# Will this change to a Trainium2 kernel pass its check?

The kernel runs 3 model parts in a row (vith, minicpm2, bitnet) on the 8 cores of one Trainium2 chip. It is written with Tile and Bass and kept as a source tree under src/, which a build step joins into one file. The check builds it, runs it in the instruction-level simulator with the race detector on, and compares the outputs with a reference. The source before the change passes.

## The change

~~~diff
--- a/src/bitnet/norm_in.py
+++ b/src/bitnet/norm_in.py
@@ -5,7 +5,7 @@
 from src.common.dims import BF16, CORES, OWN, P
 from src.common.exchange import box, gather_tiles, scatter
 def run(k):
-    x, h = k.scratch((P, c.TILES, OWN), BF16, "b_x", 1), k.buf("b_h")[:]
+    x, h = k.scratch((P, c.TILES, OWN), BF16, "pT", 3), k.buf("b_h")[:]
     y = k.buf("m_yA")[:, :, :OWN]
     k.nc.vector.tensor_copy(x[:, :n, :], y)
     k.nc.vector.tensor_copy(x[:, n:, :], y[:, : c.TILES - n, :])
--- a/src/bitnet/plan.py
+++ b/src/bitnet/plan.py
@@ -28,9 +28,9 @@
     a.buf("b_cs_row", (2, P), BF16, "start", "v_attn")
     a.buf("b_cs", (P, 2), F32, "start", "v_attn")
     a.buf("b_h", (P, c.TILES, OWN), BF16, "m_ffnB", "b_qkv")
-    a.buf("b_hT", (P, c.TILES, c.T), BF16, "b_qkv", "b_qkv")
+    a.buf("b_hT", (P, c.TILES, c.T), BF16, "m_ffnB", "b_qkv")
     a.buf("b_rows", (OWN, c.D), BF16, "m_ffnB", "b_attn")
-    a.buf("b_qkv", (c.T, Q_OWN + 2 * KV_OWN), BF16, "b_qkv", "b_attn")
+    a.buf("b_qkv", (c.T, Q_OWN + 2 * KV_OWN), BF16, "m_ffnB", "b_attn")
     a.buf("b_cols", (P, c.HEADS + 2 * KV, SEQ), BF16, "b_attn", "b_attn")
     a.buf("b_turned", (P, c.HEADS + KV, SEQ), BF16, "b_attn", "b_attn")
     a.buf("b_mix", (P, c.HEADS, SEQ), BF16, "b_attn", "b_out")
--- a/src/bitnet/rope.py
+++ b/src/bitnet/rope.py
@@ -14,7 +14,7 @@
     nc.tensor.transpose(ps, k.buf("b_cs_row")[:], k.buf("ident")[:2, :2])
     nc.vector.tensor_copy(cs[:], ps)
     nc.vector.tensor_scalar_mul(cs[HALF:, 1:2], cs[HALF:, 1:2], -1.0)
-    other = k.scratch((P, P), BF16, "b_rope_sin", 1)
+    other = k.scratch((P, P), BF16, "pT", 3)
     for h in range(2):
         here, there = slice(h * HALF, (h + 1) * HALF), slice((1 - h) * HALF, (2 - h) * HALF)
         nc.vector.tensor_scalar_mul(other[:, here], ident[:, there], cs[:, 1:2])
--- a/src/common/arena.py
+++ b/src/common/arena.py
@@ -1,7 +1,7 @@
 import random
 from dataclasses import dataclass
 from src.common.dims import P, size
-LIMIT = 185 * 1024
+LIMIT = 189 * 1024
 GRAIN = 64
 ORDERS = 200
 @dataclass
--- a/src/common/down.py
+++ b/src/common/down.py
@@ -7,7 +7,7 @@
         acc = k.bank("mm", (P, PAIR, tokens))
         for m in range(PAIR):
             cols = slice((a + m) * P, (a + m + 1) * P)
-            accumulate(k.nc, acc[:, m, :], [(w[: cfg.FF_P, f, cols], hid[: cfg.FF_P, f, :]) for f in range(cfg.FF_TILES)])
+            k.latest = accumulate(k.nc, acc[:, m, :], [(w[: cfg.FF_P, f, cols], hid[: cfg.FF_P, f, :]) for f in range(cfg.FF_TILES)])
         out = part[:, :, a : a + PAIR, :].rearrange("p s m t -> p m s t")
         k.copy(out, acc.rearrange("p m (s t) -> p m s t", s=CORES))
         yield
--- a/src/common/groups.py
+++ b/src/common/groups.py
@@ -19,6 +19,8 @@
         return range(self.first, self.first + self.chunks)
 A, B = Group("A", 0, 2), Group("B", 2, 2)
 GROUPS = (A, B)
+def group_of(t):
+    return next(g for g in GROUPS if t in g.range)
 def in_order(gathered, i, g):
     return gathered[:, :, i, :].rearrange("p r (t j) -> p t r j", t=g.chunks)
 def by_owner(gathered, i):
--- a/src/common/matmul.py
+++ b/src/common/matmul.py
@@ -1,7 +1,8 @@
 def accumulate(nc, out, pairs):
-    last = len(pairs) - 1
+    last, inst = len(pairs) - 1, None
     for i, (lhsT, rhs) in enumerate(pairs):
-        nc.tensor.matmul(out, lhsT=lhsT, rhs=rhs, start=i == 0, stop=i == last)
+        inst = nc.tensor.matmul(out, lhsT=lhsT, rhs=rhs, start=i == 0, stop=i == last)
+    return inst
 def fold(nc, out, ident, parts):
     accumulate(nc, out, [(ident, p) for p in parts])
 
--- a/src/common/softmax.py
+++ b/src/common/softmax.py
@@ -17,7 +17,7 @@
         k.nc.tensor.transpose(ps[:, b, :], it.p[:, b * P : (b + 1) * P], k.buf("ident")[:])
     it.pT = k.scratch((P, 4, P), BF16, "pT", 3)
     k.copy(it.pT[:, : it.blocks, :], ps)
-def attend(k, cfg, chunks, blocks_of, scores, values, out_of):
+def attend(k, cfg, chunks, blocks_of, scores, values, out_of, done):
     nc, heads, hd = k.nc, cfg.HEADS, cfg.HD
     items = [Item(t, h, blocks_of(t)) for t in chunks for h in range(heads)]
     totals, accs = {}, {}
@@ -43,5 +43,6 @@
                 inv = k.scratch((P, heads), F32, "sm_inv", 2)
                 nc.vector.reciprocal(inv[:], totals[it.t][:])
                 nc.vector.tensor_mul(out_of(it.t), acc, inv[:].unsqueeze(2).broadcast_to([P, heads, hd]))
+                done(it.t)
         yield
 
--- a/src/common/weave.py
+++ b/src/common/weave.py
@@ -1,10 +1,10 @@
-def run(*steps):
-    for s in steps:
+def run(*stages):
+    for s in stages:
         for _ in s:
             pass
-def chain(*parts):
-    for p in parts:
-        yield from p
+def chain(*stages):
+    for s in stages:
+        yield from s
 def call(f, *args):
     f(*args)
     yield
@@ -13,15 +13,18 @@
         if next(steps, "end") == "end":
             return
         yield
-def weave(main, *fillers):
-    left = [[after, every, iter(steps), True] for after, every, steps in fillers]
-    for n, _ in enumerate(main):
-        for f in left:
-            after, every, steps, alive = f
-            if alive and n + 1 >= after and (n + 1 - after) % every == 0:
-                f[3] = next(steps, "end") != "end"
+def weave(main, *script):
+    at = {}
+    for n, steps, count in script:
+        at.setdefault(n, []).append((steps, count))
+    n = 0
+    for n, _ in enumerate(main, 1):
+        for steps, count in at.pop(n, ()):
+            yield from limit(steps, count or 10**6)
         yield
-    for f in left:
-        if f[3]:
-            yield from f[2]
+    for n in sorted(at):
+        for steps, count in at[n]:
+            yield from limit(steps, count or 10**6)
+def spread(steps, first, every=1, times=100, count=1):
+    return [(first + i * every, steps, count) for i in range(times)]
 
--- a/src/minicpm2/attention.py
+++ b/src/minicpm2/attention.py
@@ -15,8 +15,9 @@
         nc.tensor.matmul(ps[:, here], lhsT=k.buf("ident")[:], rhs=k.buf("causal")[:], start=False, stop=True)
     def out_of(t):
         return mix[:, t - g.first, :].rearrange("p (h e) -> p h e", h=c.HEADS)
-    yield from softmax.attend(k, c, g.range, lambda t: t + 1, scores, lambda it, b: k.buf("m_v")[:, b, :], out_of)
-def send(k, g):
-    out = box(k, f"{g.name}1", CORES, c.COLS)[: g.mine]
-    scatter_mix(k, out, k.buf(f"m_mix{g.name}")[:])
+    def done(t):
+        if t == g.range[-1]:
+            out = box(k, f"{g.name}1", CORES, c.COLS)[: g.mine]
+            scatter_mix(k, out, mix[:])
+    yield from softmax.attend(k, c, g.range, lambda t: t + 1, scores, lambda it, b: k.buf("m_v")[:, b, :], out_of, done)
 
--- a/src/minicpm2/ffn.py
+++ b/src/minicpm2/ffn.py
@@ -10,13 +10,13 @@
         acc = k.bank("mm", (c.FF_P, 2, g.tokens))
         cols = slice(f * c.FF_P, (f + 1) * c.FF_P)
         for i, w in enumerate(("m_wg", "m_wu")):
-            accumulate(nc, acc[:, i, :], [(k.buf(w)[:, m, cols], by_owner(h, m)) for m in range(c.TILES)])
+            k.latest = accumulate(nc, acc[:, i, :], [(k.buf(w)[:, m, cols], by_owner(h, m)) for m in range(c.TILES)])
             yield
         gate, rise = acc[:, 0, :], acc[:, 1, :]
-        t = k.scratch((P, g.tokens), F32, "silu", 2)[: c.FF_P, :]
+        t = k.scratch((P, g.tokens), F32, "p", 3)[: c.FF_P, :]
         nc.scalar.activation(t, gate, ACT.Tanh, scale=0.5)
         nc.vector.scalar_tensor_tensor(t, t, 1.0, gate, ALU.add, ALU.mult)
-        k.latest = nc.vector.scalar_tensor_tensor(hid[:, f, :], t, 0.5, rise, ALU.mult, ALU.mult)
+        nc.vector.scalar_tensor_tensor(hid[:, f, :], t, 0.5, rise, ALU.mult, ALU.mult)
 def run(k, g):
     part = k.buf(f"m_part{g.name}")
     yield from up(k, g)
--- a/src/minicpm2/plan.py
+++ b/src/minicpm2/plan.py
@@ -26,7 +26,7 @@
     a.buf("m_wo", (P, c.TILES, c.D), BF16, "v_attn", "m_ffnA")
     a.buf("m_wg", (P, c.TILES, c.FF_TILES * c.FF_P), BF16, "v_ffnA", "m_ffnB")
     a.buf("m_wu", (P, c.TILES, c.FF_TILES * c.FF_P), BF16, "v_ffnA", "m_ffnB")
-    a.buf("m_wdown", (c.FF_P, c.FF_TILES, c.D), BF16, "v_ffnB", "m_ffnB")
+    a.buf("m_wdown", (c.FF_P, c.FF_TILES, c.D), BF16, "v_ffnA", "m_ffnB")
     a.buf("m_qA", (P, c.T), BF16, "m_qkvA", "m_qkvB")
     a.buf("m_qB", (c.HD, c.T), BF16, "m_qkvA", "m_qkvB")
     a.buf("m_kk", (P, c.T), BF16, "m_qkvA", "m_qkvB")
--- a/src/minicpm2/qkv.py
+++ b/src/minicpm2/qkv.py
@@ -9,9 +9,9 @@
     nc, w, hg, kk = k.nc, k.buf("m_wqkv"), box(k, f"{g.name}0", CORES, c.TILES, g.mine), k.buf("m_kk")
     acc = k.bank("mm", (P, 2, g.tokens))
     for i in (1, 0):
-        accumulate(nc, acc[:, i, :], [(w[:, m, i * P : (i + 1) * P], in_order(hg, m, g)) for m in range(c.TILES)])
+        k.latest = accumulate(nc, acc[:, i, :], [(w[:, m, i * P : (i + 1) * P], in_order(hg, m, g)) for m in range(c.TILES)])
         yield
-    raw = k.scratch((P, 2, g.tokens), BF16, "rope_raw", 1)
+    raw = k.scratch((P, 2, g.tokens), BF16, "pT", 3)
     nc.scalar.copy(raw[:], acc)
     yield from values(k, g)
     lo, hi, every = slice(0, c.HD), slice(c.HD, P), slice(0, P)
@@ -22,7 +22,7 @@
     nc, w, hg = k.nc, k.buf("m_wqkv"), box(k, f"{g.name}0", CORES, c.TILES, g.mine)
     acc = k.bank("mm", (c.HD, g.tokens))
     accumulate(nc, acc, [(w[:, m, Q + K :], in_order(hg, m, g)) for m in range(c.TILES)])
-    cols = k.scratch((c.HD, g.tokens), BF16, "v_cols", 1)
+    cols = k.scratch((c.HD, g.tokens), BF16, "pT", 3)
     nc.scalar.copy(cols[:], acc)
     yield
     ps = k.bank("tr", (P, g.chunks, c.HD), BF16)
--- a/src/minicpm2/rope.py
+++ b/src/minicpm2/rope.py
@@ -18,7 +18,7 @@
     nc.vector.tensor_scalar_mul(perm[:], perm[:], s[:, 0:1])
     yield
     for i in range(2):
-        four = k.scratch((P, CHUNKS, 4, TURNED), BF16, "rope_raw", 1)
+        four = k.scratch((P, CHUNKS, 4, TURNED), BF16, "pT", 3)
         nc.gpsimd.tensor_copy(four[:], rows[:, i, :, :].unsqueeze(2).broadcast_to([P, CHUNKS, 4, TURNED]))
         ps = k.bank("tr", (P, CHUNKS, P), BF16)
         for t in range(CHUNKS):
--- a/src/schedule.py
+++ b/src/schedule.py
@@ -11,7 +11,7 @@
 from src.common.exchange import Wire
 from src.common.groups import A, B
 from src.common.stream import Stream
-from src.common.weave import call, chain, limit, run, weave
+from src.common.weave import call, chain, run, spread, weave
 from src.minicpm2 import attention as m_attention
 from src.minicpm2 import ffn as m_ffn
 from src.minicpm2 import handover as m_handover
@@ -44,6 +44,7 @@
     minicpm2_to_bitnet(k, stream)
     bitnet(k, stream)
 def vith_start(k, stream):
+    pid = k.nc.gpsimd.partition_id()
     v_norm_in.load(k)
     v_norm_in.load_gains(k)
     stream.issue(v_plan.QKV_LOADS)
@@ -52,70 +53,61 @@
     consts.make(k)
     v_norm_in.normalize(k, 0)
     v_norm_in.normalize_on_act(k, 1)
+    v_norm_in.load_own_rows(k, pid)
     v_norm_in.prepare(k)
     v_norm_in.turn(k, A)
     v_norm_in.normalize(k, 2)
     vectors.turn(k)
     v_qkv.prepare(k)
     v_norm_in.normalize(k, 3)
-    run(v_qkv.run(k, A))
-    v_norm_in.turn(k, B)
-    run(v_qkv.run(k, B))
     stream.issue(v_plan.LOADS)
-    v_norm_in.load_own_rows(k)
     m_rope.load(k)
     b_rope.load(k)
     b_out_proj.load_gain(k)
+    run(v_qkv.run(k, A))
+    v_norm_in.turn(k, B)
+    small = chain(*(call(v_norm_in.turn_own_rows, k, g) for g in (A, B)), m_rope.make(k), call(b_rope.make, k))
+    run(weave(v_qkv.run(k, B), *spread(small, 2)))
 def vith_middle(k, stream):
     b_cache.load_keys(k, stream)
     stream.issue(m_plan.LOADS[:4])
-    run(v_attention.run(k, A))
-    v_attention.send(k, A)
-    small = chain(call(v_norm_in.turn_own_rows, k, A), call(v_norm_in.turn_own_rows, k, B), m_rope.make(k), call(b_rope.make, k))
-    run(weave(v_attention.run(k, B), (1, 1, small)))
-    v_attention.send(k, B)
+    run(v_attention.run(k))
+    keys = b_cache.turn_keys(k)
     run(v_out_proj.project(k, A))
-    keys = b_cache.turn_keys(k)
-    run(weave(v_out_proj.normalize(k, A), (1, 1, limit(keys, 4))))
+    run(weave(v_out_proj.normalize(k, A), *spread(keys, 1, times=3)))
     run(v_out_proj.project(k, B))
-    run(weave(v_out_proj.normalize(k, B), (1, 1, limit(keys, 4))))
+    run(weave(v_out_proj.normalize(k, B), *spread(keys, 1, times=3)))
     return keys
 def vith_to_minicpm2(k, stream, keys):
-    loads = chain(call(stream.issue, m_plan.LOADS[4:5], True), call(stream.issue, m_plan.LOADS[5:6], True))
-    run(weave(v_ffn.run(k, A), (1, 1, keys), (2, 2, loads)))
+    loads = [(2 + i, call(stream.issue, [load], True), 0) for i, load in enumerate(m_plan.LOADS[4:])]
+    run(weave(v_ffn.run(k, A), *spread(keys, 1, times=9), *loads))
     first = chain(call(v_handover.finish, k, A), m_norm_in.run(k, A))
-    run(weave(v_ffn.run(k, B), (6, 1, first), (6, 1, call(stream.issue, m_plan.LOADS[6:], True))))
-    run(m_qkv.heads(k, A))
-    second = chain(call(v_handover.finish, k, B), m_norm_in.run(k, B))
-    run(weave(m_attention.run(k, A), (4, 1, second)))
-    m_attention.send(k, A)
-    run(v_handover.rows(k, A))
+    run(weave(v_ffn.run(k, B), *spread(first, 5)))
+    qkv = chain(m_qkv.heads(k, A), call(v_handover.finish, k, B))
+    run(weave(qkv, (1, call(stream.issue, b_plan.LOADS[:3], True), 0)))
+    run(weave(m_attention.run(k, A), *spread(m_norm_in.run(k, B), 1), (3, v_handover.rows(k, A), 0)))
 def minicpm2_to_bitnet(k, stream):
-    run(m_qkv.heads(k, B))
-    stream.issue(b_plan.LOADS[:3], True)
+    run(weave(m_qkv.heads(k, B), (1, call(b_cache.load_values, k, stream), 0)))
     run(m_out_proj.project(k, A))
-    values = call(b_cache.load_values, k, stream)
-    run(weave(m_attention.run(k, B), (1, 1, m_out_proj.normalize(k, A)), (6, 1, values)))
-    m_attention.send(k, B)
-    run(v_handover.rows(k, B))
-    second = chain(m_out_proj.project(k, B), m_out_proj.normalize(k, B), call(stream.issue, b_plan.LOADS[4:5], True))
-    run(weave(m_ffn.run(k, A), (3, 1, second), (2, 1, call(stream.issue, b_plan.LOADS[3:4], True))))
-    v_handover.store(k)
-    first = chain(call(m_handover.finish, k, A), b_norm_in.run(k), m_handover.turn_rows(k, A), call(b_norm_in.send_rows, k))
-    run(weave(m_ffn.run(k, B), (6, 1, first)))
+    run(weave(m_attention.run(k, B), *spread(m_out_proj.normalize(k, A), 1), (6, v_handover.rows(k, B), 0)))
+    second = m_out_proj.normalize(k, B)
+    ffn = [(2, m_out_proj.project(k, B), 0), *spread(second, 3), (9, call(stream.issue, b_plan.LOADS[3:4], True), 0)]
+    ffn += [(10, call(v_handover.store, k), 0), (11, call(stream.issue, b_plan.LOADS[4:5], True), 0)]
+    run(weave(m_ffn.run(k, A), *ffn))
+    first = chain(call(m_handover.finish, k, A), b_norm_in.run(k))
+    ffn = [*spread(first, 5, times=4), (8, m_handover.turn_rows(k, A), 0), (9, call(b_norm_in.send_rows, k), 0)]
+    ffn += [(10, chain(call(b_norm_in.in_order, k), call(b_qkv.run, k), call(b_qkv.send, k)), 0)]
+    run(weave(m_ffn.run(k, B), *ffn))
 def bitnet(k, stream):
-    b_norm_in.in_order(k)
-    b_qkv.run(k)
-    b_qkv.send(k)
+    m_handover.send_rows(k, A)
     stream.issue(b_plan.LOADS[5:], True)
-    m_handover.send_rows(k, A)
     b_attention.run(k)
     b_attention.send(k)
-    b_plan.load_down(k, stream)
     m_handover.finish(k, B)
     run(m_handover.turn_rows(k, B))
     b_out_proj.project(k)
     b_out_proj.send(k)
+    b_plan.load_down(k, stream)
     m_handover.send_rows(k, B)
     m_handover.store(k, A)
     b_out_proj.normalize(k)
--- a/src/vith/attention.py
+++ b/src/vith/attention.py
@@ -1,17 +1,23 @@
 from src.common import softmax
 from src.common.dims import CHUNKS, CORES, P
 from src.common.exchange import box, scatter_mix
+from src.common.groups import group_of
 from src.vith.config import C as c
-def run(k, g):
-    v, mix = k.buf("v_v"), k.buf(f"v_mix{g.name}")
+def run(k):
+    v = k.buf("v_v")
     def scores(it, ps):
         q = k.buf("v_qT")[:, it.h, it.t * P : (it.t + 1) * P]
         k.nc.tensor.matmul(ps, lhsT=q, rhs=k.buf("v_kT")[:, it.h, :], start=True, stop=True)
     def values(it, b):
         return v[:, b, it.h * c.HD : (it.h + 1) * c.HD]
     def out_of(t):
-        return mix[:, t - g.first, :].rearrange("p (h e) -> p h e", h=c.HEADS)
-    yield from softmax.attend(k, c, g.range, lambda t: CHUNKS, scores, values, out_of)
+        g = group_of(t)
+        return k.buf(f"v_mix{g.name}")[:, t - g.first, :].rearrange("p (h e) -> p h e", h=c.HEADS)
+    def done(t):
+        g = group_of(t)
+        if t == g.range[-1]:
+            send(k, g)
+    yield from softmax.attend(k, c, range(CHUNKS), lambda t: CHUNKS, scores, values, out_of, done)
 def send(k, g):
     out = box(k, f"{g.name}1", CORES, c.COLS)[: g.mine]
     scatter_mix(k, out, k.buf(f"v_mix{g.name}")[:])
--- a/src/vith/ffn.py
+++ b/src/vith/ffn.py
@@ -9,8 +9,8 @@
     for f in range(c.FF_TILES):
         acc = k.bank("mm", (P, g.tokens))
         cols = slice(f * P, (f + 1) * P)
-        accumulate(nc, acc, [(k.buf("v_wup")[:, i, cols], by_owner(h, i)) for i in range(c.TILES)])
-        k.latest = nc.scalar.activation(hid[:, f, :], acc, ACT.Gelu_apprx_tanh, bias=vectors.col(k, "vith_b_up", f))
+        k.latest = accumulate(nc, acc, [(k.buf("v_wup")[:, i, cols], by_owner(h, i)) for i in range(c.TILES)])
+        nc.scalar.activation(hid[:, f, :], acc, ACT.Gelu_apprx_tanh, bias=vectors.col(k, "vith_b_up", f))
         yield
 def run(k, g):
     part = k.buf(f"v_part{g.name}")
--- a/src/vith/norm_in.py
+++ b/src/vith/norm_in.py
@@ -14,9 +14,8 @@
     burst(k, "gains", gb, [(gb[:, i, :], k.ins[n].rearrange("(p k) -> p k", p=P)) for i, n in enumerate(names)], k.nc.scalar)
 def load_bias(k):
     burst(k, "bias_v", k.buf("v_bv"), [(k.buf("v_bv")[:], k.ins["vith_b_v"].unsqueeze(0))], k.nc.sync)
-def load_own_rows(k):
+def load_own_rows(k, pid):
     pool = k.nc.gpsimd
-    pid = pool.partition_id()
     for g in GROUPS:
         xs = k.buf(f"v_xs{g.name}")
         for i, t in enumerate(g.range):
@@ -64,7 +63,7 @@
 def prepare(k):
     k.nc.vector.tensor_copy(k.buf("v_gb32")[:], k.buf("v_gb")[:])
 def turn_own_rows(k, g):
-    rows = k.scratch((P, c.TILES, g.mine), BF16, "own_cols", 1)
+    rows = k.scratch((P, c.TILES, g.mine), BF16, "pT", 3)
     transpose.to_columns(k, rows[:], k.buf(f"v_xs{g.name}")[:], c.TILES)
     bias = vectors.cols(k, "vith_b_o").unsqueeze(2).broadcast_to([P, c.TILES, g.mine])
     k.nc.gpsimd.tensor_add(k.buf(f"v_x{g.name}")[:], rows[:], bias)
~~~

## Review

The change moves scratch tags, buffer lifetimes, the arena limit, k.latest and the weave order. Which files make up the kernel, and how is the tree of sources laid out?

~~~text
$ wc -l src/*
    1 src/NAME
   80 src/bitnet/attention.py
   22 src/bitnet/cache.py
   13 src/bitnet/config.py
   39 src/bitnet/ffn.py
   24 src/bitnet/norm_in.py
   39 src/bitnet/out_proj.py
   50 src/bitnet/plan.py
   23 src/bitnet/qkv.py
   22 src/bitnet/rope.py
  206 src/build.py
   62 src/common/arena.py
   28 src/common/banks.py
   18 src/common/consts.py
   14 src/common/dims.py
   18 src/common/down.py
   54 src/common/exchange.py
   26 src/common/groups.py
   20 src/common/kernel.py
   19 src/common/layer.py
    6 src/common/matmul.py
   52 src/common/norms.py
    4 src/common/order.py
    9 src/common/output.py
   20 src/common/residual.py
   26 src/common/root.py
   46 src/common/softmax.py
   41 src/common/stream.py
   20 src/common/transpose.py
   32 src/common/vectors.py
   26 src/common/weave.py
   30 src/main.py
   21 src/minicpm2/attention.py
    4 src/minicpm2/config.py
   24 src/minicpm2/ffn.py
   14 src/minicpm2/handover.py
    8 src/minicpm2/norm_in.py
   11 src/minicpm2/out_proj.py
   45 src/minicpm2/plan.py
   31 src/minicpm2/qkv.py
   40 src/minicpm2/rope.py
  126 src/schedule.py
   17 src/vith/attention.py
    2 src/vith/config.py
   19 src/vith/ffn.py
   19 src/vith/handover.py
   70 src/vith/norm_in.py
   13 src/vith/out_proj.py
   54 src/vith/plan.py
   28 src/vith/qkv.py
 1636 total
~~~

The list shows 50 files, with schedule.py at 126 lines and arena.py at 62. In which order does src/schedule.py emit stages now, and what are the named stages?

~~~text
$ cat -n src/schedule.py | sed -n '20,99p'
20	from src.minicpm2 import plan as m_plan
21	from src.minicpm2 import qkv as m_qkv
22	from src.minicpm2 import rope as m_rope
23	from src.minicpm2.config import C as M
24	from src.vith import attention as v_attention
25	from src.vith import ffn as v_ffn
26	from src.vith import handover as v_handover
27	from src.vith import norm_in as v_norm_in
28	from src.vith import out_proj as v_out_proj
29	from src.vith import plan as v_plan
30	from src.vith import qkv as v_qkv
31	from src.vith.config import C as V
32	PHASES = [
33	    "start", "v_qkv", "v_attn", "v_out", "v_ffnA", "v_ffnB",
34	    "m_qkvA", "m_qkvB", "m_ffnA", "m_ffnA2", "m_ffnB", "b_qkv", "b_attn", "b_out", "b_ffn", "end",
35	]
36	DRAM = {"y0": (V.T, V.D), "y1": (M.T, M.D), "y2": (N.T, N.D)}
37	SENDS = 25
38	def program(k, stack):
39	    stream = Stream(k)
40	    vith_start(k, stream)
41	    k.wire = Wire(k, stack, SENDS, DRAM)
42	    keys = vith_middle(k, stream)
43	    vith_to_minicpm2(k, stream, keys)
44	    minicpm2_to_bitnet(k, stream)
45	    bitnet(k, stream)
46	def vith_start(k, stream):
47	    v_norm_in.load(k)
48	    v_norm_in.load_gains(k)
49	    stream.issue(v_plan.QKV_LOADS)
50	    v_norm_in.load_bias(k)
51	    vectors.load(k)
52	    consts.make(k)
53	    v_norm_in.normalize(k, 0)
54	    v_norm_in.normalize_on_act(k, 1)
55	    v_norm_in.prepare(k)
56	    v_norm_in.turn(k, A)
57	    v_norm_in.normalize(k, 2)
58	    vectors.turn(k)
59	    v_qkv.prepare(k)
60	    v_norm_in.normalize(k, 3)
61	    run(v_qkv.run(k, A))
62	    v_norm_in.turn(k, B)
63	    run(v_qkv.run(k, B))
64	    stream.issue(v_plan.LOADS)
65	    v_norm_in.load_own_rows(k)
66	    m_rope.load(k)
67	    b_rope.load(k)
68	    b_out_proj.load_gain(k)
69	def vith_middle(k, stream):
70	    b_cache.load_keys(k, stream)
71	    stream.issue(m_plan.LOADS[:4])
72	    run(v_attention.run(k, A))
73	    v_attention.send(k, A)
74	    small = chain(call(v_norm_in.turn_own_rows, k, A), call(v_norm_in.turn_own_rows, k, B), m_rope.make(k), call(b_rope.make, k))
75	    run(weave(v_attention.run(k, B), (1, 1, small)))
76	    v_attention.send(k, B)
77	    run(v_out_proj.project(k, A))
78	    keys = b_cache.turn_keys(k)
79	    run(weave(v_out_proj.normalize(k, A), (1, 1, limit(keys, 4))))
80	    run(v_out_proj.project(k, B))
81	    run(weave(v_out_proj.normalize(k, B), (1, 1, limit(keys, 4))))
82	    return keys
83	def vith_to_minicpm2(k, stream, keys):
84	    loads = chain(call(stream.issue, m_plan.LOADS[4:5], True), call(stream.issue, m_plan.LOADS[5:6], True))
85	    run(weave(v_ffn.run(k, A), (1, 1, keys), (2, 2, loads)))
86	    first = chain(call(v_handover.finish, k, A), m_norm_in.run(k, A))
87	    run(weave(v_ffn.run(k, B), (6, 1, first), (6, 1, call(stream.issue, m_plan.LOADS[6:], True))))
88	    run(m_qkv.heads(k, A))
89	    second = chain(call(v_handover.finish, k, B), m_norm_in.run(k, B))
90	    run(weave(m_attention.run(k, A), (4, 1, second)))
91	    m_attention.send(k, A)
92	    run(v_handover.rows(k, A))
93	def minicpm2_to_bitnet(k, stream):
94	    run(m_qkv.heads(k, B))
95	    stream.issue(b_plan.LOADS[:3], True)
96	    run(m_out_proj.project(k, A))
97	    values = call(b_cache.load_values, k, stream)
98	    run(weave(m_attention.run(k, B), (1, 1, m_out_proj.normalize(k, A)), (6, 1, values)))
99	    m_attention.send(k, B)
~~~

The file list gave arena.py 62 lines, and the change raises its LIMIT from 185 KiB to 189 KiB. How does the arena place buffers, and what does it check?

~~~text
$ cat -n src/common/arena.py | sed -n '1,62p'
1	import random
2	from dataclasses import dataclass
3	from src.common.dims import P, size
4	LIMIT = 185 * 1024
5	GRAIN = 64
6	ORDERS = 200
7	@dataclass
8	class Buffer:
9	    name: str
10	    shape: tuple
11	    dtype: object
12	    first: int
13	    last: int
14	    offset: int = -1
15	    @property
16	    def bytes(self):
17	        n = size(self.dtype)
18	        for d in self.shape[1:]:
19	            n *= d
20	        return -(-n // GRAIN) * GRAIN
21	    def meets(self, other):
22	        return self.first <= other.last and other.first <= self.last
23	def fit(order):
24	    done, offsets = [], {}
25	    for b in order:
26	        at = 0
27	        for o in sorted((o for o in done if o.meets(b)), key=lambda o: offsets[o.name]):
28	            if offsets[o.name] - at >= b.bytes:
29	                break
30	            at = max(at, offsets[o.name] + o.bytes)
31	        offsets[b.name] = at
32	        done.append(b)
33	    return offsets
34	class Arena:
35	    def __init__(self, stages):
36	        self.at = {s: i for i, s in enumerate(stages)}
37	        self.buffers, self.tiles, self.pool = {}, {}, None
38	    def buf(self, name, shape, dtype, first, last):
39	        assert name not in self.buffers and shape[0] <= P, name
40	        self.buffers[name] = Buffer(name, tuple(shape), dtype, self.at[first], self.at[last])
41	    def solve(self):
42	        rng, best = random.Random(1), None
43	        for n in range(ORDERS):
44	            noise = {b.name: 1 + (0.6 * rng.random() if n else 0) for b in self.buffers.values()}
45	            order = sorted(self.buffers.values(), key=lambda b: (-b.bytes * noise[b.name], b.first, b.name))
46	            offsets = fit(order)
47	            peak = max(offsets[b.name] + b.bytes for b in order)
48	            if best is None or peak < best[0]:
49	                best = (peak, offsets)
50	            if peak <= LIMIT:
51	                break
52	        self.peak = best[0]
53	        assert self.peak <= LIMIT, f"SBUF plan needs {self.peak} bytes"
54	        for b in self.buffers.values():
55	            b.offset = best[1][b.name]
56	    def open(self, pool):
57	        self.pool = pool
58	    def tile(self, name):
59	        if name not in self.tiles:
60	            b = self.buffers[name]
61	            self.tiles[name] = self.pool.tile(list(b.shape), b.dtype, name=name, tag=name, offset=b.offset)
62	        return self.tiles[name]
~~~

Those lines of arena.py show that the phases decide who may share bytes. Which phases and load lists does src/bitnet/plan.py give, above all LOADS[:3], which the change issues earlier?

~~~text
$ cat -n src/bitnet/plan.py | sed -n '1,50p'
1	from src.bitnet.config import C as c
2	from src.bitnet.config import FF_LAST, FF_OWN, KV, KV_OWN, PAIRS, PAST, Q_OWN, SEQ
3	from src.common.dims import BF16, CORES, F32, OWN, P
4	from src.common.stream import Load
5	ALL = ("core_a", "core_b", "hbm")
6	SHARDS = {f"bitnet_{n}": (None, ALL) for n in ("w_q", "w_k", "w_v", "w_o", "w_gate", "w_up", "w_down")}
7	SHARDS |= {f"bitnet_{n}": (ALL, None, None, None) for n in ("k_past", "v_past")}
8	VECTORS = [("bitnet_g_a", c.TILES, P)]
9	LOADS = [
10	    Load("b_wqkv", "bitnet_w_q", pieces=2, cols=(0, Q_OWN)),
11	    Load("b_wqkv", "bitnet_w_k", cols=(Q_OWN, Q_OWN + KV_OWN)),
12	    Load("b_wqkv", "bitnet_w_v", cols=(Q_OWN + KV_OWN, Q_OWN + 2 * KV_OWN)),
13	    Load("b_wo", "bitnet_w_o", pieces=2),
14	    Load("b_wg", "bitnet_w_gate", "(p k) n -> p k n", pieces=2),
15	    Load("b_wu", "bitnet_w_up", "(p k) n -> p k n", pieces=2),
16	]
17	def plan(a):
18	    a.buf("b_kn", (P, PAIRS // 4, 4, c.HD), BF16, "v_attn", "v_ffnA")
19	    a.buf("b_kT", (P, PAIRS, PAST), BF16, "v_out", "b_attn")
20	    a.buf("b_vn", (PAST, PAIRS, c.HD), BF16, "m_qkvB", "b_attn")
21	    a.buf("b_wqkv", (P, c.TILES, Q_OWN + 2 * KV_OWN), BF16, "m_qkvA", "b_qkv")
22	    a.buf("b_wo", (P, c.TILES, Q_OWN), BF16, "m_ffnA", "b_out")
23	    a.buf("b_wg", (P, c.TILES, FF_OWN), BF16, "m_ffnA2", "b_ffn")
24	    a.buf("b_wu", (P, c.TILES, FF_OWN), BF16, "b_qkv", "b_ffn")
25	    a.buf("b_wd", (c.FF_P, CORES, c.FF_TILES, Q_OWN), BF16, "b_qkv", "end")
26	    a.buf("b_rope", (P, P), BF16, "start", "b_attn")
27	    a.buf("b_gm", (P, c.TILES), BF16, "start", "b_ffn")
28	    a.buf("b_cs_row", (2, P), BF16, "start", "v_attn")
29	    a.buf("b_cs", (P, 2), F32, "start", "v_attn")
30	    a.buf("b_h", (P, c.TILES, OWN), BF16, "m_ffnB", "b_qkv")
31	    a.buf("b_hT", (P, c.TILES, c.T), BF16, "b_qkv", "b_qkv")
32	    a.buf("b_rows", (OWN, c.D), BF16, "m_ffnB", "b_attn")
33	    a.buf("b_qkv", (c.T, Q_OWN + 2 * KV_OWN), BF16, "b_qkv", "b_attn")
34	    a.buf("b_cols", (P, c.HEADS + 2 * KV, SEQ), BF16, "b_attn", "b_attn")
35	    a.buf("b_turned", (P, c.HEADS + KV, SEQ), BF16, "b_attn", "b_attn")
36	    a.buf("b_mix", (P, c.HEADS, SEQ), BF16, "b_attn", "b_out")
37	    a.buf("b_mixT", (P, c.HEADS, c.T), BF16, "b_out", "b_out")
38	    a.buf("b_x1", (c.T, Q_OWN), F32, "b_out", "end")
39	    a.buf("b_x1h", (c.T, Q_OWN), BF16, "b_out", "b_ffn")
40	    a.buf("b_ssq", (c.T, 1), F32, "b_out", "b_ffn")
41	    a.buf("b_h2", (c.T, c.D), BF16, "b_out", "b_ffn")
42	    a.buf("b_h2T", (P, c.TILES, c.T), BF16, "b_out", "b_ffn")
43	    a.buf("b_hid", (c.FF_P, c.FF_TILES, c.T), BF16, "b_ffn", "end")
44	    a.buf("b_y2", (c.T, Q_OWN), BF16, "end", "end")
45	def load_down(k, stream):
46	    tile, full = k.buf("b_wd"), c.FF_P * (c.FF_TILES - 1)
47	    rows = k.ins["bitnet_w_down"].rearrange("(r l) n -> r l n", r=CORES)
48	    copies = [(tile[:, :, f, :], rows[:, f * c.FF_P : (f + 1) * c.FF_P, :].rearrange("r p n -> p r n")) for f in range(c.FF_TILES - 1)]
49	    copies.append((tile[:FF_LAST, :, c.FF_TILES - 1, :], rows[:, full:, :].rearrange("r p n -> p r n")))
50	    stream.fill(tile, copies, k.latest)
~~~

The change moves the boxes' senders to other places. Which code names each box, and which calls send or read it, so that the reuse order can be checked?

~~~text
$ grep -rnE 'box\(k|scatter_tiles\(|gather_tiles\(|scatter_mix\(|wire\.send\(|cc\.|box_|SUMS' src
src/minicpm2/handover.py:7:    acc = down.folded(k, box(k, f"{g.name}1", CORES, c.TILES, g.mine))
src/minicpm2/norm_in.py:8:    gather_tiles(k, box(k, f"{g.name}0", CORES, c.TILES, g.mine), h)
src/minicpm2/attention.py:20:    out = box(k, f"{g.name}1", CORES, c.COLS)[: g.mine]
src/minicpm2/attention.py:21:    scatter_mix(k, out, k.buf(f"m_mix{g.name}")[:])
src/minicpm2/ffn.py:8:    nc, h, hid = k.nc, box(k, f"{g.name}0", CORES, c.TILES, g.mine), k.buf(f"m_hid{g.name}")
src/minicpm2/ffn.py:24:    scatter_tiles(k, box(k, f"{g.name}1", CORES, c.TILES, g.mine), part[:])
src/minicpm2/out_proj.py:6:    mix = box(k, f"{g.name}1", c.D)[: g.mine]
src/minicpm2/out_proj.py:11:    gather_tiles(k, box(k, f"{g.name}0", CORES, c.TILES, g.mine), h2)
src/minicpm2/qkv.py:9:    nc, w, hg, kk = k.nc, k.buf("m_wqkv"), box(k, f"{g.name}0", CORES, c.TILES, g.mine), k.buf("m_kk")
src/minicpm2/qkv.py:22:    nc, w, hg = k.nc, k.buf("m_wqkv"), box(k, f"{g.name}0", CORES, c.TILES, g.mine)
src/common/down.py:12:        k.copy(out, acc.rearrange("p m (s t) -> p m s t", s=CORES))
src/common/down.py:17:    fold(k.nc, acc.rearrange("p m t -> p (m t)"), k.buf("ident")[:], [recv[:, r, :, :].rearrange("p m t -> p (m t)") for r in range(CORES)])
src/common/root.py:14:                cc.remote_dma(
src/common/root.py:20:            cc.wait_inc(sem, total, acquire=[out_of(r) for r in range(1, CORES) for out_of, _ in moves])
src/common/exchange.py:10:SUMS = "sums"
src/common/exchange.py:13:        arena.buf(f"box_{name}", (p, cols), BF16, first, last)
src/common/exchange.py:14:    arena.buf(f"box_{SUMS}", (P, 8), F32, first, last)
src/common/exchange.py:27:        boxes = [k.buf(f"box_{name}")[:] for name in (*BOXES, SUMS)]
src/common/exchange.py:30:        self.sems = list(self.cc.sems)
src/common/exchange.py:36:            total += self.cc.remote_dma_broadcast_einops(m.out, m.src, remote_sem=sem, **m.how)
src/common/exchange.py:37:        self.cc.wait_inc(sem, total, acquire=[m.out for m in moves])
src/common/exchange.py:38:def box(k, name, *dims):
src/common/exchange.py:42:    v = k.buf(f"box_{name}")[:, :n]
src/common/exchange.py:47:def gather_tiles(k, out, src):
src/common/exchange.py:49:    k.wire.send(gather(out.rearrange("p r m t -> p r (m t)"), flat, "R p f -> S p R f"))
src/common/exchange.py:50:def scatter_tiles(k, out, src):
src/common/exchange.py:52:    k.wire.send(scatter(flat(out), flat(src), "R p S f -> S p R f"))
src/common/exchange.py:53:def scatter_mix(k, out, src):
src/common/exchange.py:54:    k.wire.send(scatter(out, src, "R (S j) t n -> S (t j) R n"))
src/vith/handover.py:9:    acc = down.folded(k, box(k, f"{g.name}1", CORES, c.TILES, g.mine))
src/vith/attention.py:16:    out = box(k, f"{g.name}1", CORES, c.COLS)[: g.mine]
src/vith/attention.py:17:    scatter_mix(k, out, k.buf(f"v_mix{g.name}")[:])
src/vith/ffn.py:8:    nc, h, hid = k.nc, box(k, f"{g.name}0", CORES, c.TILES, g.mine), k.buf(f"v_hid{g.name}")
src/vith/ffn.py:19:    scatter_tiles(k, box(k, f"{g.name}1", CORES, c.TILES, g.mine), part[:])
src/vith/out_proj.py:6:    mix = box(k, f"{g.name}1", c.D)[: g.mine]
src/vith/out_proj.py:11:    gather_tiles(k, box(k, f"{g.name}0", CORES, c.TILES, g.mine), k.buf(f"v_h2{g.name}")[:])
src/bitnet/norm_in.py:13:    gather_tiles(k, box(k, "A0", CORES, c.TILES, OWN), h)
src/bitnet/norm_in.py:18:    k.wire.send(scatter(box(k, "X", Q_OWN), rows[:], "R j (S n) -> S (R j) n"))
src/bitnet/norm_in.py:20:    src = box(k, "A0", CORES, c.TILES, OWN)[:, :SENDERS, :, :].rearrange("p r m j -> p m r j")
src/bitnet/attention.py:80:    k.wire.send(gather(box(k, "A0", CORES, COLS), flat, "R p f -> S p R f"))
(53 lines in all)
~~~

The softmax file uses tags p and pT with three slots. In which order does attend allocate p, pT and the sums, yield, and read them, so that tiles from woven stages may take slots in between?

~~~text
$ cat -n src/common/softmax.py | sed -n '1,46p'
1	from dataclasses import dataclass
2	from src.common.dims import ACT, ALU, AX, BF16, F32, P
3	@dataclass
4	class Item:
5	    t: int
6	    h: int
7	    blocks: int
8	    p: object = None
9	    pT: object = None
10	def softmax(k, scores, p, total):
11	    low = k.scratch((P, 1), F32, "sm_low", 3)
12	    k.nc.vector.tensor_reduce(low[:], scores, AX.X, ALU.max, negate=True)
13	    k.nc.scalar.activation(p, scores, ACT.Exp, bias=low[:], accum_out=total)
14	def turn(k, it):
15	    ps = k.bank("tr", (P, it.blocks, P), BF16)
16	    for b in range(it.blocks):
17	        k.nc.tensor.transpose(ps[:, b, :], it.p[:, b * P : (b + 1) * P], k.buf("ident")[:])
18	    it.pT = k.scratch((P, 4, P), BF16, "pT", 3)
19	    k.copy(it.pT[:, : it.blocks, :], ps)
20	def attend(k, cfg, chunks, blocks_of, scores, values, out_of):
21	    nc, heads, hd = k.nc, cfg.HEADS, cfg.HD
22	    items = [Item(t, h, blocks_of(t)) for t in chunks for h in range(heads)]
23	    totals, accs = {}, {}
24	    for i in range(len(items) + 2):
25	        if i < len(items):
26	            it = items[i]
27	            if it.h == 0:
28	                totals[it.t] = k.scratch((P, heads), F32, "sm_total", 3)
29	            ps = k.bank("sc", (P, it.blocks * P))
30	            scores(it, ps)
31	            it.p = k.scratch((P, 512), BF16, "p", 3)
32	            softmax(k, ps, it.p[:, : it.blocks * P], totals[it.t][:, it.h : it.h + 1])
33	        if 0 <= i - 1 < len(items):
34	            turn(k, items[i - 1])
35	        if i >= 2:
36	            it = items[i - 2]
37	            if it.h == 0:
38	                accs[it.t] = k.bank("ac", (P, heads, hd))
39	            acc = accs[it.t]
40	            for b in range(it.blocks):
41	                nc.tensor.matmul(acc[:, it.h, :], lhsT=it.pT[:, b, :], rhs=values(it, b), start=b == 0, stop=b == it.blocks - 1)
42	            if it.h == heads - 1:
43	                inv = k.scratch((P, heads), F32, "sm_inv", 2)
44	                nc.vector.reciprocal(inv[:], totals[it.t][:])
45	                nc.vector.tensor_mul(out_of(it.t), acc, inv[:].unsqueeze(2).broadcast_to([P, heads, hd]))
46	        yield
~~~

The change makes raw and cols share tag pT in src/minicpm2/qkv.py and rows in the same tag elsewhere. How long does each pT tile live there between its write and last read?

~~~text
$ cat -n src/minicpm2/qkv.py | sed -n '1,31p'
1	from src.common.dims import BF16, CORES, P
2	from src.common.exchange import box
3	from src.common.groups import in_order
4	from src.common.matmul import accumulate
5	from src.minicpm2 import rope
6	from src.minicpm2.config import C as c
7	from src.minicpm2.config import K, Q
8	def heads(k, g):
9	    nc, w, hg, kk = k.nc, k.buf("m_wqkv"), box(k, f"{g.name}0", CORES, c.TILES, g.mine), k.buf("m_kk")
10	    acc = k.bank("mm", (P, 2, g.tokens))
11	    for i in (1, 0):
12	        accumulate(nc, acc[:, i, :], [(w[:, m, i * P : (i + 1) * P], in_order(hg, m, g)) for m in range(c.TILES)])
13	        yield
14	    raw = k.scratch((P, 2, g.tokens), BF16, "rope_raw", 1)
15	    nc.scalar.copy(raw[:], acc)
16	    yield from values(k, g)
17	    lo, hi, every = slice(0, c.HD), slice(c.HD, P), slice(0, P)
18	    outs = [(1, hi, kk[hi, g.cols]), (1, lo, k.buf("m_qB")[:, g.cols]), (0, every, k.buf("m_qA")[:, g.cols])]
19	    yield from rope.turn(k, raw[:], g, outs)
20	    nc.scalar.copy(kk[lo, g.cols], kk[hi, g.cols])
21	def values(k, g):
22	    nc, w, hg = k.nc, k.buf("m_wqkv"), box(k, f"{g.name}0", CORES, c.TILES, g.mine)
23	    acc = k.bank("mm", (c.HD, g.tokens))
24	    accumulate(nc, acc, [(w[:, m, Q + K :], in_order(hg, m, g)) for m in range(c.TILES)])
25	    cols = k.scratch((c.HD, g.tokens), BF16, "v_cols", 1)
26	    nc.scalar.copy(cols[:], acc)
27	    yield
28	    ps = k.bank("tr", (P, g.chunks, c.HD), BF16)
29	    for t in range(g.chunks):
30	        nc.tensor.transpose(ps[:, t, :], cols[:, t * P : (t + 1) * P], k.buf("ident")[: c.HD, : c.HD])
31	    nc.scalar.copy(k.buf("m_v")[:, g.first : g.first + g.chunks, :], ps)
~~~

In softmax.py the pT tile that one iteration fills is read in the next, after that iteration has filled another; in qkv.py raw is still to be read when cols is taken. The chain of m_handover.finish and the BitNet norm stage runs with four spread steps in the new weave. What does src/bitnet/norm_in.py's run yield through, and what stands after the last yield?

~~~text
$ cat -n src/bitnet/norm_in.py | sed -n '1,24p'
1	from src.bitnet.config import C as c
2	from src.bitnet.config import IN_TILES as n
3	from src.bitnet.config import Q_OWN, SENDERS
4	from src.common import norms, vectors
5	from src.common.dims import BF16, CORES, OWN, P
6	from src.common.exchange import box, gather_tiles, scatter
7	def run(k):
8	    x, h = k.scratch((P, c.TILES, OWN), BF16, "b_x", 1), k.buf("b_h")[:]
9	    y = k.buf("m_yA")[:, :, :OWN]
10	    k.nc.vector.tensor_copy(x[:, :n, :], y)
11	    k.nc.vector.tensor_copy(x[:, n:, :], y[:, : c.TILES - n, :])
12	    yield from norms.rms_norm(k, h, x[:], vectors.cols(k, "bitnet_g_a"), c.EPS)
13	    gather_tiles(k, box(k, "A0", CORES, c.TILES, OWN), h)
14	def send_rows(k):
15	    rows, d = k.buf("b_rows"), n * P
16	    k.nc.gpsimd.tensor_copy(rows[:, :d], k.buf("m_rowsA")[:OWN, :])
17	    k.nc.gpsimd.tensor_copy(rows[:, d:], k.buf("m_rowsA")[:OWN, : c.D - d])
18	    k.wire.send(scatter(box(k, "X", Q_OWN), rows[:], "R j (S n) -> S (R j) n"))
19	def in_order(k):
20	    src = box(k, "A0", CORES, c.TILES, OWN)[:, :SENDERS, :, :].rearrange("p r m j -> p m r j")
21	    out = k.buf("b_hT")[:].rearrange("p m (r j) -> p m r j", j=OWN)
22	    half = c.TILES // 2
23	    k.nc.vector.tensor_copy(out[:, :half], src[:, :half])
24	    k.nc.scalar.copy(out[:, half:], src[:, half:])
~~~

The earlier list of boxes was cut before the rest of the BitNet senders. Which box literals do the BitNet files name, what do root.py's exchanges use, and who sends rows to DRAM?

~~~text
$ grep -rnE 'box\(k, "|wire\.|root\.|root import|\.dram|dram\[|collective|send_rows|own_rows|partition_id' src
src/minicpm2/handover.py:11:def send_rows(k, g):
src/minicpm2/handover.py:12:    output.send_rows(k, k.buf(f"m_rows{g.name}")[:], g, "y1")
src/schedule.py:65:    v_norm_in.load_own_rows(k)
src/schedule.py:74:    small = chain(call(v_norm_in.turn_own_rows, k, A), call(v_norm_in.turn_own_rows, k, B), m_rope.make(k), call(b_rope.make, k))
src/schedule.py:104:    first = chain(call(m_handover.finish, k, A), b_norm_in.run(k), m_handover.turn_rows(k, A), call(b_norm_in.send_rows, k))
src/schedule.py:111:    m_handover.send_rows(k, A)
src/schedule.py:119:    m_handover.send_rows(k, B)
src/common/output.py:3:def send_rows(k, rows, g, name):
src/common/output.py:4:    every = k.wire.dram[name]
src/common/output.py:7:    root.send(k, [(place(t), rows[i * OWN : (i + 1) * OWN, :]) for i, t in enumerate(g.range)])
src/common/output.py:9:    root.store(k, out[g.cols, :], k.wire.dram[name][g.cols, :])
src/common/root.py:10:    sem, cc = k.wire.take(), k.wire.cc
src/common/exchange.py:26:        self.dram = {name: k.nc.dram_tensor(name, list(shape), BF16) for name, shape in dram.items()}
src/common/exchange.py:28:        whole = [t[tuple(slice(None) for _ in t.shape)] for t in self.dram.values()]
src/common/exchange.py:29:        self.cc = stack.enter_context(k.tc.collective(replica_groups=WORLD, shared_outs=[*boxes, *whole], sems=sends))
src/common/exchange.py:49:    k.wire.send(gather(out.rearrange("p r m t -> p r (m t)"), flat, "R p f -> S p R f"))
src/common/exchange.py:52:    k.wire.send(scatter(flat(out), flat(src), "R p S f -> S p R f"))
src/common/exchange.py:54:    k.wire.send(scatter(out, src, "R (S j) t n -> S (t j) R n"))
src/vith/handover.py:16:    output.send_rows(k, out[:], g, "y0")
src/vith/norm_in.py:17:def load_own_rows(k):
src/vith/norm_in.py:19:    pid = pool.partition_id()
src/vith/norm_in.py:66:def turn_own_rows(k, g):
src/bitnet/norm_in.py:13:    gather_tiles(k, box(k, "A0", CORES, c.TILES, OWN), h)
src/bitnet/norm_in.py:14:def send_rows(k):
src/bitnet/norm_in.py:18:    k.wire.send(scatter(box(k, "X", Q_OWN), rows[:], "R j (S n) -> S (R j) n"))
src/bitnet/norm_in.py:20:    src = box(k, "A0", CORES, c.TILES, OWN)[:, :SENDERS, :, :].rearrange("p r m j -> p m r j")
src/bitnet/attention.py:80:    k.wire.send(gather(box(k, "A0", CORES, COLS), flat, "R p f -> S p R f"))
src/bitnet/ffn.py:25:    moves, every = [], box(k, "B1", CORES, c.FF_TILES, c.T)
src/bitnet/ffn.py:30:    k.wire.send(*moves)
src/bitnet/ffn.py:32:    hid, w, acc = box(k, "B1", CORES, c.FF_TILES, c.T), k.buf("b_wd"), k.bank("mm", (c.T, Q_OWN))
src/bitnet/ffn.py:37:    every = k.wire.dram["y2"]
src/bitnet/ffn.py:38:    root.send(k, [(lambda rank: every[:, rank * Q_OWN : (rank + 1) * Q_OWN], k.buf("b_y2")[:])])
src/bitnet/ffn.py:39:    root.store(k, out[:, :], every[:, :])
src/bitnet/out_proj.py:10:    src = box(k, "A0", CORES, c.HEADS, SEQ).rearrange("p r h b -> p h r b")
src/bitnet/out_proj.py:17:    nc.vector.tensor_add(x1[:], acc, box(k, "X", Q_OWN)[: c.T])
src/bitnet/out_proj.py:22:    rows = gather(box(k, "B0", CORES, Q_OWN)[: c.T], k.buf("b_x1h")[:], "R p n -> S p R n")
src/bitnet/out_proj.py:24:    k.wire.send(rows, gather(sums, k.buf("b_ssq")[:], "R p n -> S p R n"))
src/bitnet/out_proj.py:31:    x1 = box(k, "B0", c.D)[: c.T, :]
src/bitnet/qkv.py:12:    every = box(k, "A1", CORES * (Q_OWN + 2 * KV_OWN))[:SEQ, :]
src/bitnet/qkv.py:23:    k.wire.send(*moves)
~~~

b_norm_in.run yields through norms.rms_norm and then sends A0, with four steps granted to it and finish together. How many yields has rms_norm in src/common/norms.py, and which banks and scratch does it hold?

~~~text
$ cat -n src/common/norms.py | sed -n '1,52p'
1	from src.common.dims import ALU, AX, BF16, F32, P
2	from src.common.matmul import accumulate
3	def over_tokens(v, tokens):
4	    return v.unsqueeze(2).broadcast_to([v.shape[0], v.shape[1], tokens])
5	def over_tiles(v, n):
6	    return v.unsqueeze(1).broadcast_to([v.shape[0], n, v.shape[1]])
7	def inverse_root(k, sums, features, eps):
8	    n = sums.shape[0]
9	    v = k.scratch((P, 1), F32, "norm_v", 2)
10	    k.nc.vector.tensor_scalar(v[:n], sums, 1.0 / features, eps, ALU.mult, ALU.add)
11	    r = k.scratch((P, 1), F32, "norm_r", 2)
12	    k.nc.gpsimd.tensor_tensor(r[:n], v[:n], k.buf("power")[:n, :1], ALU.pow)
13	    return r[:n]
14	def spread(k, column):
15	    n = column.shape[0]
16	    diag = k.scratch((P, 32), F32, "norm_diag", 2)
17	    k.nc.vector.tensor_scalar_mul(diag[:n, :n], k.buf("ident32")[:n, :n], column)
18	    yield
19	    out = k.bank("st", (P, n))
20	    k.nc.tensor.matmul(out, lhsT=k.buf("ones32")[:n, :], rhs=diag[:n, :n], start=True, stop=True)
21	    return out
22	def sum_squares(k, sq):
23	    out = k.bank("st", (sq.shape[2], 1))
24	    accumulate(k.nc, out, [(sq[:, i, :], k.buf("ones")[:, :1]) for i in range(sq.shape[1])])
25	    return out
26	def scale_rows(k, sq, features, eps):
27	    yield
28	    r = inverse_root(k, sum_squares(k, sq), features, eps)
29	    return (yield from spread(k, r))
30	def layer_norm(k, out, x, gain, bias, eps):
31	    nc, n, tokens = k.nc, x.shape[1], x.shape[2]
32	    part = k.scratch((P, tokens), F32, "norm_part", 2)
33	    nc.vector.tensor_reduce(part[:], x.rearrange("p m t -> p t m"), AX.X, ALU.add)
34	    yield
35	    sums = k.bank("st", (P, tokens))
36	    nc.tensor.matmul(sums, lhsT=k.buf("ones32")[:], rhs=part[:], start=True, stop=True)
37	    c = k.scratch((P, n, tokens), F32, "norm_c", 2)
38	    nc.vector.scalar_tensor_tensor(c[:], over_tiles(sums, n), -1.0 / (n * P), x, ALU.mult, ALU.add)
39	    sq = k.scratch((P, n, tokens), BF16, "norm_sq", 2)
40	    nc.scalar.square(sq[:], c[:])
41	    nc.vector.tensor_mul(c[:], c[:], over_tokens(gain, tokens))
42	    r = yield from scale_rows(k, sq[:], n * P, eps)
43	    nc.vector.tensor_mul(c[:], c[:], over_tiles(r, n))
44	    nc.vector.tensor_add(out, c[:], over_tokens(bias, tokens))
45	def rms_norm(k, out, x, gain, eps):
46	    nc, n, tokens = k.nc, x.shape[1], x.shape[2]
47	    sq = k.scratch((P, n, tokens), BF16, "norm_sq", 2)
48	    nc.scalar.square(sq[:], x)
49	    c = k.scratch((P, n, tokens), F32, "norm_c", 2)
50	    nc.vector.tensor_mul(c[:], x, over_tokens(gain, tokens))
51	    r = yield from scale_rows(k, sq[:], n * P, eps)
52	    nc.vector.tensor_mul(out, c[:], over_tiles(r, n))
~~~

The two yields that rms_norm passes and the send tail make three steps; with one for finish, the four granted steps are exact. How many banks do the rings mm, tr, sc, ac and st have?

~~~text
$ grep -rnE 'ring|bank|RINGS|self\.|"(mm|tr|sc|ac|st)"' src/common/banks.py
3:RINGS = {
4:    "mm": 3,
5:    "sc": 2,
6:    "tr": 1,
7:    "ac": 1,
8:    "st": 1,
10:assert sum(RINGS.values()) == 8
13:        self.pools = {
15:            for name, n in RINGS.items()
17:    def take(self, ring, shape, dtype=F32):
23:        v = self.pools[ring].tile([P, wide], dtype, name=ring, tag=ring)[: shape[0], :cols]
~~~

Rows are now sent to DRAM in the middle of attention, and stored in the middle of m_ffn A. Which engine, semaphore and branch does src/common/root.py use for the send and the store?

~~~text
$ cat -n src/common/root.py | sed -n '1,26p'
1	from concourse import mybir
2	from concourse.replica_groups import get_cc_xor_peer_info
3	from src.common.dims import CORES
4	NODE = 128
5	def arms(k):
6	    for arm in k.tc.SwitchCoreId([mybir.EngineType.Pool], n=NODE):
7	        rank = arm.logical % CORES
8	        yield rank, get_cc_xor_peer_info(arm.logical, rank)
9	def send(k, moves):
10	    sem, cc = k.wire.take(), k.wire.cc
11	    for rank, peer in arms(k):
12	        if rank:
13	            for out_of, src in moves:
14	                cc.remote_dma(
15	                    out_of(rank), src, remote_sem=sem,
16	                    pid=peer.peer_pid, routing_id=peer.peer_routing_id, dma_engine_mask=peer.peer_dma_mask,
17	                )
18	        else:
19	            total = sum(bin(get_cc_xor_peer_info(r, r).peer_dma_mask).count("1") for r in range(1, CORES)) * len(moves)
20	            cc.wait_inc(sem, total, acquire=[out_of(r) for r in range(1, CORES) for out_of, _ in moves])
21	            for out_of, src in moves:
22	                k.nc.gpsimd.dma_start(out=out_of(0), in_=src)
23	def store(k, out, buffer):
24	    for rank, _ in arms(k):
25	        if rank == 0:
26	            k.nc.gpsimd.dma_start(out=out, in_=buffer)
~~~

The lines gave mm three banks, tr, ac and st one each; that listing does not say which ring each common helper takes. root.py sends and stores inside switch arms on the Pool engine; wait_inc, the local copies and the store stand in rank 0's arm. The step counts follow from the lines read; SBUF totals and b_qkv bank use stay open. Does the check accept the changed kernel?

## Verdict

1. The change moves stages, loads and sends, shares tags pT and p, widens three buffer lifetimes and raises LIMIT.
2. Steps: b_norm_in.run needs two rms_norm yields (norms.py 18, 27) and a final resume. With finish, that is four, exactly what is granted at 5 to 8, so A0 is sent before in_order at 10.
3. Boxes: b_qkv.send overwrites A1 (bitnet/qkv.py 12) during m_ffn B. The A1 read in m_handover.finish feeds m_yA, b_h and the A0 gather that all senders await, as before.
4. Slots: softmax.py holds one pT tile with its reads still to come across a yield; qkv.py holds raw and cols. No pT user seen is woven into MiniCPM attention. At step 2 of m_ffn A one acc is pending, and mm has three banks (banks.py 4).
5. Phases: b_wqkv starts at m_qkvA, b_vn at m_qkvB; b_hT, b_qkv and m_wdown are widened to their new first use.
6. GpSimd: at attention step 3 the B0 send precedes v_handover.rows, so rank 0's wait likely blocks nothing needed.
7. Weightiest and open: whether the arena solves within 189 KiB and fits beside scratch. Removed tags likely pay for the increase. Names in build.py and b_qkv's banks are also unread. Likely passes.

Forecast: passes.

## The check

~~~text
tile_stack_vith_minicpm2_bitnet.py: 48 modules, 1484 lines
Relative error of output 0 in the simulator: 3.507e-03
Relative error of output 1 in the simulator: 3.944e-03
Relative error of output 2 in the simulator: 6.907e-03
1 passed
~~~

## What the pass rests on

The check passed, so the granted four steps sufficed. The count in spread(first, 5, times=4) decides whether the A0 gather exists before b_qkv.send writes A1. What do the lines of src/bitnet/qkv.py read and send, and in which order?

~~~text
$ cat -n src/bitnet/qkv.py | sed -n '1,23p'
1	from src.bitnet.config import C as c
2	from src.bitnet.config import KV_OWN, Q_OWN, SEQ
3	from src.common.dims import CORES
4	from src.common.exchange import box, scatter
5	from src.common.matmul import accumulate
6	def run(k):
7	    acc = k.bank("mm", (c.T, Q_OWN + 2 * KV_OWN))
8	    accumulate(k.nc, acc, [(k.buf("b_hT")[:, m, :], k.buf("b_wqkv")[:, m, :]) for m in range(c.TILES)])
9	    k.nc.scalar.copy(k.buf("b_qkv")[:], acc)
10	def arrived(k):
11	    at, out = 0, []
12	    every = box(k, "A1", CORES * (Q_OWN + 2 * KV_OWN))[:SEQ, :]
13	    for n in (Q_OWN, KV_OWN, KV_OWN):
14	        out.append(every[:, at : at + CORES * n])
15	        at += CORES * n
16	    return out
17	def send(k):
18	    moves, at = [], 0
19	    for rows, n in zip(arrived(k), (Q_OWN, KV_OWN, KV_OWN)):
20	        out = rows.rearrange("b (r n) -> b r n", n=n)
21	        moves.append(scatter(out, k.buf("b_qkv")[:, at : at + n], "R (S b) n -> S b R n"))
22	        at += n
23	    k.wire.send(*moves)
~~~

Dropping a step would leave one of the 25 collective semaphores untaken. What do the lines of lib/concourse/tile.py naming unused semaphores or wait_inc say about a semaphore that no send uses?

~~~text
$ grep -rnE 'unused|never (used|waited)|sems=|def wait_inc|left over' lib/concourse/tile.py
(library or docs, not printed)
~~~

qkv.py lines 8 to 23 show that b_qkv.send writes A1 with data from b_hT, hence from A0 in in_order; the tile.py search did not show a rule for an untaken semaphore. With one step fewer, the A0 gather is not traced. Does the run then report an unordered access to A1, or only wrong values?

The count times=4 gives the chain of m_handover.finish and b_norm_in.run one step for finish, two for the yields of rms_norm and one for the tail that sends A0. With times=3 the tail is not run. in_order then reads the older contents of A0, and the other cores' b_qkv.send no longer waits, through the A0 arrivals, for this core's read of A1 in finish. The overwrite of A1 by a faster core should then be a data race; otherwise the BitNet output should be wrong.

~~~diff
--- a/src/schedule.py
+++ b/src/schedule.py
@@ -95,7 +95,7 @@
     ffn += [(10, call(v_handover.store, k), 0), (11, call(stream.issue, b_plan.LOADS[4:5], True), 0)]
     run(weave(m_ffn.run(k, A), *ffn))
     first = chain(call(m_handover.finish, k, A), b_norm_in.run(k))
-    ffn = [*spread(first, 5, times=4), (8, m_handover.turn_rows(k, A), 0), (9, call(b_norm_in.send_rows, k), 0)]
+    ffn = [*spread(first, 5, times=3), (8, m_handover.turn_rows(k, A), 0), (9, call(b_norm_in.send_rows, k), 0)]
     ffn += [(10, chain(call(b_norm_in.in_order, k), call(b_qkv.run, k), call(b_qkv.send, k)), 0)]
     run(weave(m_ffn.run(k, B), *ffn))
 def bitnet(k, stream):
~~~

The kernel should build, and the simulator should stop with a RaceCondition on box_A1 between a remote write of b_qkv.send and the read in m_handover.finish for group A; failing that, output 2 is likely wrong.

~~~text
tile_stack_vith_minicpm2_bitnet.py: 48 modules, 1484 lines
E   concourse.bass_interp.WorkerRaceCondition: Worker process crashed during simulation: 1 (exit code 1), 2 (exit code 1), 5 (exit code 1), 7 (exit code 1)
E   Worker 1 raised bass_rust.RaceCondition: Multi-core race on box_A1_580: prior op issued by core 0, current op issued by core 4 (detected on core 0)
E   WRITE(box_A1_580) without proper synchronization with prior op READ(box_A1_580) which is core 0 PE instruction #3078, but this WRITE is only synchronized with core 0 PE instructions through #2948.
E   Prior Instruction I-3114 :  PE Matmult out=[dt.float32@mm_3109_set:[[512, 128], [1, 384]]] in=[dt.bfloat16@box_A1_580_set+1536:[[3840, 128], [1, 384]], dt.bfloat16@ident_170_set:[[128, 128], [1, 128]]] start_tensor_calc=False stop_tensor_calc=False tile_size=(128, 128) tile_position=(0, 0) ldweights=False  layer=timed_kernel
E   Current Instruction I-3268 :  PL RemoteDMABroadcastHostgenTriggerAnt wait:S[Activation_88]>=100 out=[dt.bfloat16@box_A1_580_set:[[3840, 12], [1, 2560]]] in=[dt.bfloat16@b_qkv_3266_set:[[480, 96], [1, 320]]] contiguous_bytes=640 remote_sem=128 remote_sem_name=collective_16_88 local_sem_update=SyncUpdate(sync_type='semaphore', id=157, ant_name='DMAHOSTGEN3_88', update_mode='sem-add-imm', update_value=16, update_reg=None) src_stride_d=3145728 src_stride_i=262144 src_stride_j=0 dst_stride_s=640 dst_stride_i=262144 dst_stride_j=0 dim_i=12 dim_j=1 dst_shared=False cce=0 cce_dtype=0 replica_group_size=8 port_peer_only=False  layer=timed_kernel
E   Prior READ AP: PhysicalAccessPattern(ap=[[3840, 128], [1, 384]], offset=1536, dtype=dt.bfloat16, dynamic_ap_info=None, memref='box_A1_580', memsetref='box_A1_580_set', shape_register=None, bass_ap=None)
E   Current WRITE AP: PhysicalAccessPattern(ap=[[3840, 12], [1, 320]], offset=1280, dtype=dt.bfloat16, dynamic_ap_info=None, memref='box_A1_580', memsetref='box_A1_580_set', shape_register=None, bass_ap=None)
E   Shadow view of prior READ:1671
E   Shadow view of current WRITE:1845
E   Prior Instruction Traceback:
E     File "test_sim_stack_vith_minicpm2_bitnet.py", line 1161, in test_tile_stack_vith_minicpm2_bitnet
E       _rtest()
E     File "test_sim_stack_vith_minicpm2_bitnet.py", line 867, in test_tile_stack_vith_minicpm2_bitnet
E       _ret = tile_stack_vith_minicpm2_bitnet_kernel(tc, ins, outs)
E     File "src/main.py:30, in tile_stack_vith_minicpm2_bitnet_kernel
E       schedule__program(common_kernel__Kernel(tc, ins, outs, arena, banks, small), stack)
E     File "src/schedule.py:44, in schedule__program
E       schedule__minicpm2_to_bitnet(k, stream)
E     File "src/schedule.py:100, in schedule__minicpm2_to_bitnet
E       common_weave__run(common_weave__weave(minicpm2_ffn__run(k, common_groups__B), *ffn))
E     File "src/common/weave.py:3, in common_weave__run
E       for _ in s:
E     File "src/common/weave.py:23, in common_weave__weave
E       yield from common_weave__limit(steps, count or 10**6)
E     File "src/common/weave.py:13, in common_weave__limit
E       if next(steps, "end") == "end":
E     File "src/common/weave.py:7, in common_weave__chain
E       yield from s
E     File "src/common/weave.py:9, in common_weave__call
E       f(*args)
E     File "src/minicpm2/handover.py:7, in minicpm2_handover__finish
E       acc = common_down__folded(k, common_exchange__box(k, f"{g.name}1", common_dims__CORES, minicpm2_config__C.TILES, g.mine))
E     File "src/common/down.py:17, in common_down__folded
E       common_matmul__fold(k.nc, acc.rearrange("p m t -> p (m t)"), k.buf("ident")[:], [recv[:, r, :, :].rearrange("p m t -> p (m t)") for r in range(common_dims__CORES)])
E     File "src/common/matmul.py:7, in common_matmul__fold
E       common_matmul__accumulate(nc, out, [(ident, p) for p in parts])
E     File "src/common/matmul.py:4, in common_matmul__accumulate
E       inst = nc.tensor.matmul(out, lhsT=lhsT, rhs=rhs, start=i == 0, stop=i == last)
E   Current Instruction Traceback:
E     File "test_sim_stack_vith_minicpm2_bitnet.py", line 1161, in test_tile_stack_vith_minicpm2_bitnet
...
E       trigger = self.tc.nc.gpsimd.remote_dma_broadcast_einops(
E     File "concourse/bass.py", line 830, in remote_dma_broadcast_einops
E   (The other workers' errors are in this exception's `raised`, and on stderr.)
1 failed
~~~

## Why

In src/schedule.py, spread(first, 5, times=4) grants m_handover.finish one step and b_norm_in.run three: rms_norm yields twice, and the third step writes b_h and issues the gather into box A0, whose wait_inc names A0 in acquire=. At step 10 in_order reads A0 for b_hT, and b_qkv.send then writes A1, which finish has read. With times=3 that third step was missing, and the simulator raised RaceCondition on box_A1: core 4's remote write from b_qkv was not synchronized with core 0's PE read in finish. The runs do not isolate the widened buffer phases, the 189 KiB limit, the shared tags pT and p or the moved loads.

In these runs, b_qkv.send's overwrite of A1 held where the A0 gather was issued between finish's read and that send, and raced where the gather was missing.

Read before the verdict: src/schedule.py:20-99, src/common/arena.py:1-62, src/bitnet/plan.py:1-50, src/common/softmax.py:1-46, src/minicpm2/qkv.py:1-31, src/bitnet/norm_in.py:1-24, src/common/norms.py:1-52, src/common/root.py:1-26.
